# Will this change to a Trainium2 kernel pass its check?

The kernel runs 3 model parts in a row (switch, bloom560, glmedge) on the 8 cores of one Trainium2 chip. It is written with Tile and Bass and kept as a source tree under src/, which a build step joins into one file. The check builds it, runs it in the instruction-level simulator with the race detector on, and compares the outputs with a reference. The source before the change passes.

## The change

~~~diff
--- a/src/bloom560/attention.py
+++ b/src/bloom560/attention.py
@@ -1,6 +1,7 @@
 from src.bloom560.qkv import K, Q, TURNED, V, Projection
 from src.common.arena import BF
 from src.common.kernel import ACTF, ALU
+from src.common.warm import warm
 PHASES = ((0, 0), (1, 0), (0, 1), (1, 1))
 SLOTS = 4
 ALL = (slice(0, 128), slice(2, 130))
@@ -130,14 +131,15 @@
     one.project(K)
     one.project(Q)
     one.project(V)
-    beside(phases[0], None, steps={3: one.turn})
+    idle = lambda bank: (lambda: warm(k, bank, 1))
+    beside(phases[0], None, steps={0: idle(7), 1: idle(7), 2: idle(7), 3: one.turn})
     def keys():
         two.project(K, one.ticks[K])
         k.pe.wait(k.nc.sync, k.pe.n)
         loads()
-    beside(phases[1], phases[0], tail=(keys, lambda: two.project(Q, one.ticks[V])))
+    beside(phases[1], phases[0], steps={i: idle(7) for i in range(4)}, tail=(keys, lambda: two.project(Q, one.ticks[V])))
     free = lambda: [(k.act, t["sent", 0])]
-    beside(phases[2], phases[1], steps={1: lambda: two.project(V, free()), 2: two.turn})
+    beside(phases[2], phases[1], steps={0: idle(6), 1: lambda: two.project(V, free()), 2: two.turn})
     beside(phases[3], phases[2])
     beside(None, phases[3])
 
--- a/src/bloom560/sections.py
+++ b/src/bloom560/sections.py
@@ -11,12 +11,12 @@
         k, "bloom_norm",
         pe="ps comb back_in ident z2 vrows wraw2 ba2 wext2 bx2 zeros",
         act="ps y0b mv2 z2t",
-        dve="ps y0b st2 mv2 z2 cols bias2 qa2 qb2 ka2 kb2 v2",
+        dve="y0b st2 mv2 z2 cols bias2 qa2 qb2 ka2 kb2 v2",
     ):
         prepare.biases(k)
         warm(k, 6, 6)
         front.norm(k, *combine.combine(k))
-        finished(k, k.dve, "z2t")
+        finished(k, k.dve, "z2t", "ps")
         prepare.pad(k)
 def attend(k):
     with section(
@@ -39,7 +39,7 @@
         k, "bloom_mlp",
         pe="ps zeros ones brow2 ident y0b got2 wo2 z3 h3t hid2 y1b odd3h " + " ".join(f"wu2_{i} wd2_{i}" for i in range(8)),
         act="ps mv2 shift2 z3 h3t gm2f bm2f hid2 cols y1b r3",
-        dve="ps st2 mv2 shift2 z3 h3t gm2f bm2f y1b junk3 r3 odd3 odd3r odd3h strip3 own3 g3 g3f w3g w3u",
+        dve="st2 mv2 shift2 z3 h3t gm2f bm2f y1b junk3 r3 odd3 odd3r odd3h strip3 own3 g3 g3f w3u",
     ):
         late = load.load_down(k, (6, 7))
         gain = glm_load.load_gain(k)
@@ -57,6 +57,6 @@
         glm_mlp.fold(k, loaded, "up", range(4))
         done = mlp.down(k, gelu, late)
         glm_front.turn(k, *glm_front.round_rows(k, done))
-        finished(k, k.dve, "x4own")
+        finished(k, k.dve, "x4own", "ps", "w3g")
         glm_mlp.fold(k, loaded, "up", range(4, 8))
 
~~~

## Review

The diff adds warm calls on banks 7 and 6 inside the attention phases and moves ps and w3g from the dve list to finished. This look opens src/bloom560/attention.py around the hunk: which PSUM banks do the phases use, and when does beside run a step?

~~~text
$ cat -n src/bloom560/attention.py | sed -n '1,80p'
1	from src.bloom560.qkv import K, Q, TURNED, V, Projection
2	from src.common.arena import BF
3	from src.common.kernel import ACTF, ALU
4	PHASES = ((0, 0), (1, 0), (0, 1), (1, 1))
5	SLOTS = 4
6	ALL = (slice(0, 128), slice(2, 130))
7	OWN = (slice(0, 64), slice(63, 127))
8	SUM = (64, 127)
9	class Phase:
10	    def __init__(self, k, x, t, projections):
11	        self.k, self.x, self.t, self.projections = k, x, t, projections
12	        self.h, self.c = PHASES[x]
13	        self.q, self.key = (k.a.qb2, k.a.kb2) if self.h else (k.a.qa2, k.a.ka2)
14	        self.tiles, self.keys = range(4 * self.c, 4 * self.c + 4), range(4 * self.c + 4)
15	    def wait_for(self, *what):
16	        for projection in self.projections[: self.c + 1]:
17	            for m in what:
18	                for counter, tick in projection.ticks[m]:
19	                    counter.wait(self.k.nc.tensor, tick)
20	    def slot(self):
21	        s = self.t["s1"]
22	        self.t["s1"] += 1
23	        if ("read", s - 2) in self.t:
24	            counter, tick = self.t["read", s - 2]
25	            counter.wait(self.k.nc.tensor, tick)
26	        return s, self.k.a.bank(2 * (s % 2), 2)
27	    def score(self, i):
28	        k, a, nc = self.k, self.k.a, self.k.nc
29	        if i == self.tiles[0]:
30	            self.wait_for(Q, K)
31	        n, (s, out) = 128 * i + 128, self.slot()
32	        for x in range(0, n, 512):
33	            last = nc.tensor.matmul(out[:, x : min(n, x + 512)], self.q[:, 128 * i : 128 * i + 128], self.key[:, x : min(n, x + 512)], start=True, stop=True)
34	        k.pe.wait(nc.vector, k.pe(last))
35	        self.t["read", s] = k.dve, k.dve(nc.vector.tensor_tensor_reduce(
36	            out=out[:, 0:n], in0=out[:, 0:n], in1=a.alibi2[:, self.h, 1024 - n : 1024], scale=-1.0, scalar=3.0e38,
37	            op0=ALU.add, op1=ALU.min, accum_out=a.negm2[:, self.h, i : i + 1],
38	        ))
39	    def terms(self):
40	        a, v, h, dve = self.k.a, self.k.nc.vector, self.h, self.k.dve
41	        own = slice(self.tiles[0], self.tiles[-1] + 1)
42	        dve.wait(v, dve.n)
43	        dve.wait(v, dve(v.tensor_tensor(a.negm2[:, h, own], a.negm2[:, h, own], a.slr2[:, h, own], op=ALU.subtract)))
44	        dve.wait(v, dve(v.tensor_copy(a.cc2[:, h, own, 0], a.negm2[:, h, own])))
45	        self.t["terms", self.x] = dve(v.tensor_tensor(a.cc2[:, h, own, 1], a.negm2[:, h, own], a.cc2[:, h, own, 0], op=ALU.subtract))
46	    def rows(self):
47	        k, a, nc = self.k, self.k.a, self.k.nc
48	        k.dve.wait(nc.tensor, self.t["terms", self.x])
49	        s, out = self.slot()
50	        for i in self.tiles:
51	            last = nc.tensor.matmul(out[0:2, 128 * (i % 4) : 128 * (i % 4) + 128], a.cc2[:, self.h, i, :], a.ident[:], start=True, stop=True)
52	        k.pe.wait(nc.scalar, k.pe(last))
53	        at = 0 if self.h else 64
54	        tick = k.act(nc.scalar.copy(self.q[at : at + 2, 512 * self.c : 512 * self.c + 512], out[0:2, 0:512]))
55	        self.t["read", s] = k.act, tick
56	        self.t["rows", self.x] = tick
57	    def weigh(self, j):
58	        k, a, nc, t, c = self.k, self.k.a, self.k.nc, self.t, self.c
59	        s = t["s2"]
60	        t["s2"] += 1
61	        lo = max(128 * j, 512 * c)
62	        n = 512 * c + 512 - lo
63	        if j == 0:
64	            self.wait_for(TURNED)
65	            k.act.wait(nc.tensor, t["rows", self.x])
66	        if s >= 2:
67	            k.act.wait(nc.tensor, t["exp", s - 2])
68	        out, diagonal = a.bank(4 + s % 2)[:, 0:n], 128 * j >= 512 * c
69	        last = nc.tensor.matmul(out, self.key[:, 128 * j : 128 * j + 128], self.q[:, lo : lo + n], start=True, stop=not diagonal)
70	        if diagonal:
71	            last = nc.tensor.matmul(out[:, 0:128], a.ident[:], a.future[:], start=False, stop=True)
72	        k.pe.wait(nc.scalar, k.pe(last))
73	        if s >= SLOTS:
74	            k.pe.wait(nc.scalar, t["mix", s - SLOTS])
75	        t["exp", s] = k.act(nc.scalar.activation(a.pt2[:, s % SLOTS, 0:n], out, ACTF.Exp, bias=a.slr2[:, self.h, j : j + 1]))
76	        self.t[self.x, j] = s
77	    def mix(self, j):
78	        k, a, nc, t, c = self.k, self.k.a, self.k.nc, self.t, self.c
79	        s, first = t[self.x, j], max(j, 4 * c)
80	        if j == 0 and self.x >= 2:
~~~

Lines 20 to 76 show score and rows using bank(2*(s%2),2) and weigh using bank(4+s%2); when beside runs a step was not shown, as the output stopped at line 80. This look continues from line 77: which banks do mix and the later stages use, and when are steps called?

~~~text
$ cat -n src/bloom560/attention.py | sed -n '77,150p'
77	    def mix(self, j):
78	        k, a, nc, t, c = self.k, self.k.a, self.k.nc, self.t, self.c
79	        s, first = t[self.x, j], max(j, 4 * c)
80	        if j == 0 and self.x >= 2:
81	            k.act.wait(nc.tensor, t["sent", self.x - 2])
82	        k.act.wait(nc.tensor, t["exp", s])
83	        for i in range(first, 4 * c + 4):
84	            out = a.bank(6 + self.x % 2)[:, 128 * (i - 4 * c) : 128 * (i - 4 * c) + 128]
85	            p = a.pt2[:, s % SLOTS, 128 * (i - first) : 128 * (i - first) + 128]
86	            last = nc.tensor.matmul(out, p, a.v2[:, j, ALL[self.h]], start=j == 0 and i == first, stop=i == j, skip_group_check=True)
87	        t["mix", s] = t["mixed", self.x] = k.pe(last)
88	    def finish(self):
89	        k, a, nc, v, dve, bank = self.k, self.k.a, self.k.nc, self.k.nc.vector, self.k.dve, 6 + self.x % 2
90	        out = a.bank(bank).rearrange("p (u e) -> p u e", u=4)
91	        k.pe.wait(v, self.t["mixed", self.x])
92	        dve.wait(v, dve(v.reciprocal(a.rec2[:, 0:4], out[:, :, SUM[self.h]])))
93	        dve.wait(nc.tensor, dve(v.tensor_tensor(a.nat2[:], out[:, :, OWN[self.h]], a.rec2[:, 0:4].unsqueeze(2).broadcast_to([128, 4, 64]), op=ALU.mult)))
94	        turned = a.bank(bank, dtype=BF)[0:64, 0:512]
95	        for u in range(4):
96	            last = nc.tensor.transpose(turned[:, 128 * u : 128 * u + 128], a.nat2[:, u, :], a.ident[:])
97	        k.pe.wait(nc.scalar, k.pe(last))
98	        mix = a.mix2[64 * self.h : 64 * self.h + 64, :, 64 * self.c : 64 * self.c + 64].rearrange("p s (b j) -> p b s j", b=2)
99	        self.t["sent", self.x] = k.act(nc.scalar.copy(mix, turned.rearrange("p (b s j) -> p b s j", b=2, s=8)))
100	def beside(one, two, steps={}, tail=()):
101	    todo = [] if two is None else list(two.keys)
102	    behind = None
103	    for i in range(4):
104	        if one is not None:
105	            one.score(one.tiles[i])
106	        for _ in range(-(-len(todo) // (4 - i))):
107	            j = todo.pop(0)
108	            two.weigh(j)
109	            if behind is not None:
110	                two.mix(behind)
111	            behind = j
112	        if i in steps:
113	            steps[i]()
114	    if one is not None:
115	        one.terms()
116	    if tail:
117	        tail[0]()
118	    if two is not None:
119	        two.mix(behind)
120	    if one is not None:
121	        one.rows()
122	    if tail:
123	        tail[1]()
124	    if two is not None:
125	        two.finish()
126	def attention(k, loads):
127	    t = {"s1": 0, "s2": 0}
128	    one, two = Projection(k, 0, (0, 1, 3, 5)), Projection(k, 1, (3, 1, 6, 6))
129	    phases = [Phase(k, x, t, (one, two)) for x in range(4)]
130	    one.project(K)
131	    one.project(Q)
132	    one.project(V)
133	    beside(phases[0], None, steps={3: one.turn})
134	    def keys():
135	        two.project(K, one.ticks[K])
136	        k.pe.wait(k.nc.sync, k.pe.n)
137	        loads()
138	    beside(phases[1], phases[0], tail=(keys, lambda: two.project(Q, one.ticks[V])))
139	    free = lambda: [(k.act, t["sent", 0])]
140	    beside(phases[2], phases[1], steps={1: lambda: two.project(V, free()), 2: two.turn})
141	    beside(phases[3], phases[2])
142	    beside(None, phases[3])
~~~

Line 84 puts mix in bank 6 + x % 2; lines 112 and 113 run a step after score and the weighs. Hazards: warm on bank 6 before sent 0 (line 99), warm on bank 7 over Projection banks (line 128), and the ps and w3g release. What does warm write, wait for and count?

~~~text
$ grep -rnE 'def warm|warm\(|zeros|def finished|finished\(' src
src/bloom560/sections.py:12:        pe="ps comb back_in ident z2 vrows wraw2 ba2 wext2 bx2 zeros",
src/bloom560/sections.py:17:        warm(k, 6, 6)
src/bloom560/sections.py:19:        finished(k, k.dve, "z2t")
src/bloom560/sections.py:24:        pe="ps ident wqkv2 zall2_0 zall2_1 vt2 qa2 qb2 ka2 kb2 cc2 future pt2 v2 nat2 zeros",
src/bloom560/sections.py:34:        warm(k, 3, 16)
src/bloom560/sections.py:40:        pe="ps zeros ones brow2 ident y0b got2 wo2 z3 h3t hid2 y1b odd3h " + " ".join(f"wu2_{i} wd2_{i}" for i in range(8)),
src/bloom560/sections.py:46:        warm(k, 2, 12)
src/bloom560/sections.py:60:        finished(k, k.dve, "x4own")
src/bloom560/load.py:3:def load_qkv(k, zeros):
src/bloom560/load.py:5:    k.pool.wait(k.nc.sync, zeros)
src/switch/experts.py:37:def down(k, hid, zeros):
src/switch/experts.py:39:    k.pool.wait(nc.tensor, zeros)
src/switch/sections.py:22:            zeros = k.pool(nc.gpsimd.memset(tile[:], 0.0))
src/switch/sections.py:52:        k.pool.wait(nc.vector, zeros)
src/switch/sections.py:69:        attention.attention(k, {"ready": ready, "zeros": zeros, "bias": got_b})
src/switch/sections.py:74:        pe="ps ident selg compact xo got1 wo1 sel h1 rhl zeros",
src/switch/sections.py:80:        warm(k, 6, 12)
src/switch/sections.py:86:        pe="ps sent_in compact hc w_e_gate w_e_up hid1 w_e_down expand eo zeros",
src/switch/sections.py:92:        warm(k, 5, 12)
src/switch/attention.py:84:    u.k.pool.wait(nc.vector, ticks["zeros"])
src/common/warm.py:1:def warm(k, bank, n):
src/common/warm.py:3:        k.nc.tensor.matmul(k.a.bank(bank), k.a.zeros[:, 0:128], k.a.zeros[:], start=True, stop=True)
src/common/order.py:16:def finished(k, counter, *names):
src/common/constants.py:15:    ("zeros", [512], BF),
src/common/constants.py:17:ALL = "ident flip future below blocks ones zeros count pos16 row16 counti"
src/common/constants.py:24:    for tile in (a.flip, a.future, a.below, a.blocks, a.zeros):
src/glmedge/sections.py:7:        pe="ps w3g w3u x4 own3 y1b hid3 wd3 zeros",
src/glmedge/sections.py:12:        warm(k, 7, 12)
src/glmedge/sections.py:15:    with section(k, "glm_sum", pe="ps ident parts3 zeros", act="ps y2b"):
src/glmedge/sections.py:16:        warm(k, 0, 12)
~~~

The grep shows the matmul of src/common/warm.py line 3 writing a full bank from zeros, with line 2 not shown, and finished at src/common/order.py line 16. The Projection banks come next: does src/bloom560/qkv.py place project or turn in bank 6 or 7, and which ticks does wait_for see?

~~~text
$ cat -n src/bloom560/qkv.py | sed -n '1,80p'
1	from src.bloom560.config import KIN
2	from src.common.arena import BF
3	from src.common.kernel import ACTF, ALU, chain
4	Q, K, V, TURNED = range(4)
5	class Projection:
6	    def __init__(self, k, c, banks):
7	        self.k, self.c, self.banks, self.ticks = k, c, banks, {}
8	    def project(self, m, free=()):
9	        k, a, c, nc, v, s = self.k, self.k.a, self.c, self.k.nc, self.k.nc.vector, self.k.nc.scalar
10	        z = (a.zall2_1 if c else a.zall2_0)[:].rearrange("p r k (b j) -> p k b r j", b=2)
11	        for counter, tick in free:
12	            counter.wait(nc.tensor, tick)
13	        cols, bank, head_a, head_b = slice(512 * c, 512 * c + 512), a.bank(self.banks[m]), slice(0, 64), slice(64, 128)
14	        k.pe.wait(s, k.pe(chain(nc, bank.rearrange("p (b r j) -> p b r j", b=2, r=8), ((a.wqkv2[:, i, m, :], z[:, i, :, :, :]) for i in range(KIN)))))
15	        if m == V:
16	            self.ticks[V] = [(k.act, k.act(s.activation(a.vt2[:, cols], bank, ACTF.Identity, bias=a.bias2[:, 2:3])))]
17	            return
18	        k.pe.wait(v, k.pe.n)
19	        tile_a, tile_b, scale, bias_a = (a.ka2, a.kb2, 1.0, a.bias2[:, 1:2]) if m == K else (a.qa2, a.qb2, 0.125, a.bias2[:, 3:4])
20	        one = k.act(s.activation(tile_a[head_a, cols], bank[head_a, :], ACTF.Identity, bias=bias_a[head_a, :], scale=scale))
21	        two = k.dve(v.tensor_scalar(tile_b[head_b, cols], bank[head_b, :], a.bias2[head_b, m : m + 1], scale, op0=ALU.add, op1=ALU.mult))
22	        self.ticks[m] = [(k.act, one), (k.dve, two)]
23	    def turn(self):
24	        k, a, c, nc = self.k, self.k.a, self.c, self.k.nc
25	        k.act.wait(nc.tensor, self.ticks[V][0][1])
26	        vt = a.bank(self.banks[TURNED], dtype=BF)[:, 0:512]
27	        for i in range(4):
28	            last = nc.tensor.transpose(vt[:, 128 * i : 128 * i + 128], a.vt2[:, 512 * c + 128 * i : 512 * c + 128 * i + 128], a.ident[:])
29	        k.pe.wait(nc.scalar, k.pe(last))
30	        out = a.v2[:, 4 * c : 4 * c + 4, :].rearrange("p i (h e) -> p i h e", h=2)[:, :, :, 0:64]
31	        self.ticks[TURNED] = [(k.act, k.act(nc.scalar.copy(out, vt.rearrange("p (i h e) -> p i h e", i=4, h=2))))]
~~~

The grep placed finished in src/common/order.py at line 16, and the diff moves ps and w3g from the dve list into it. What do section and finished do with a counter and a tile name, and where does a release fall?

~~~text
$ cat -n src/common/order.py | sed -n '1,60p'
1	from contextlib import contextmanager
2	class Counter:
3	    def __init__(self, tc, name, engine):
4	        self.sem, self.engine, self.n = tc.alloc_semaphore(name), engine, 0
5	        self.seen = {}
6	    def __call__(self, ins, by=1):
7	        ins.then_inc(self.sem, by)
8	        self.n += by
9	        return self.n
10	    def wait(self, engine, tick):
11	        if tick > self.seen.get(engine, 0):
12	            engine.wait_ge(self.sem, tick)
13	            self.seen[engine] = tick
14	    def reset(self):
15	        self.n, self.seen = 0, {}
16	def finished(k, counter, *names):
17	    k.early.setdefault((counter.sem, counter.n), []).extend(getattr(k.a, x)[:] for x in names)
18	@contextmanager
19	def section(k, name, **uses):
20	    counters = dict(pe=k.pe, act=k.act, dve=k.dve, pool=k.pool)
21	    for c in counters.values():
22	        c.reset()
23	    k.stream.reset()
24	    k.early, done = {}, {}
25	    with k.tc.tile_critical(name=name, done=done):
26	        yield
27	        for which, names in uses.items():
28	            c = counters[which]
29	            assert c.n, (name, which)
30	            done.setdefault((c.sem, c.n), []).extend(getattr(k.a, x)[:] for x in names.split())
31	        for key, tensors in (*k.early.items(), *k.stream.done.items()):
32	            done.setdefault(key, []).extend(tensors)
~~~

qkv.py line 16 gives the ACT tick of V, line 31 that of TURNED; order.py lines 17 to 32 key a release to the counter value at the finished line. Line 128 puts two.V and two.TURNED in bank 6, with no bank 7. Where in lib/concourse is the race detector?

~~~text
$ grep -rnE '[Rr]ace.?(detect|condition)|class .*[Rr]ace|RaceError|data race' lib/concourse
(library or docs, not printed)
~~~

The sections.py hunks come next: order.py line 17 takes the counter value at the finished line. What runs after finished in bloom_norm and bloom_mlp, and which accesses of ps and w3g remain there?

~~~text
$ cat -n src/bloom560/sections.py | sed -n '1,64p'
1	from src.bloom560 import attention, front, load, mlp, outproj, prepare
2	from src.common.norm import LN_EXP
3	from src.common.order import finished, section
4	from src.common.warm import warm
5	from src.glmedge import front as glm_front
6	from src.glmedge import load as glm_load
7	from src.glmedge import mlp as glm_mlp
8	from src.switch import combine
9	def begin(k):
10	    with section(
11	        k, "bloom_norm",
12	        pe="ps comb back_in ident z2 vrows wraw2 ba2 wext2 bx2 zeros",
13	        act="ps y0b mv2 z2t",
14	        dve="ps y0b st2 mv2 z2 cols bias2 qa2 qb2 ka2 kb2 v2",
15	    ):
16	        prepare.biases(k)
17	        warm(k, 6, 6)
18	        front.norm(k, *combine.combine(k))
19	        finished(k, k.dve, "z2t")
20	        prepare.pad(k)
21	def attend(k):
22	    with section(
23	        k, "bloom_attention",
24	        pe="ps ident wqkv2 zall2_0 zall2_1 vt2 qa2 qb2 ka2 kb2 cc2 future pt2 v2 nat2 zeros",
25	        act="ps bias2 qa2 ka2 qb2 vt2 v2 slr2 pt2 mix2",
26	        dve="ps bias2 qb2 kb2 alibi2 negm2 slr2 cc2 rec2 nat2",
27	        pool="strip3 odd3",
28	    ):
29	        glm_front.constants(k)
30	        def loads():
31	            load.load_up(k, (2, 7))
32	            load.load_row_biases(k)
33	            load.load_down(k, range(2, 6))
34	        warm(k, 3, 16)
35	        attention.attention(k, loads)
36	def feed(k):
37	    nc = k.nc
38	    with section(
39	        k, "bloom_mlp",
40	        pe="ps zeros ones brow2 ident y0b got2 wo2 z3 h3t hid2 y1b odd3h " + " ".join(f"wu2_{i} wd2_{i}" for i in range(8)),
41	        act="ps mv2 shift2 z3 h3t gm2f bm2f hid2 cols y1b r3",
42	        dve="ps st2 mv2 shift2 z3 h3t gm2f bm2f y1b junk3 r3 odd3 odd3r odd3h strip3 own3 g3 g3f w3g w3u",
43	    ):
44	        late = load.load_down(k, (6, 7))
45	        gain = glm_load.load_gain(k)
46	        warm(k, 2, 12)
47	        ticks = outproj.project(k)
48	        k.pe.wait(nc.sync, ticks[1])
49	        loaded = glm_load.load_gate_up(k) | {"g": gain}
50	        ready = outproj.norm(k, ticks)
51	        glm_front.own_rows(k)
52	        gelu = mlp.up(k, ready)
53	        k.pe.wait(nc.sync, k.pe.n)
54	        glm_load.load_down(k)
55	        nc.scalar.preload_act_table_set(LN_EXP)
56	        glm_mlp.fold(k, loaded, "gate", range(8))
57	        glm_mlp.fold(k, loaded, "up", range(4))
58	        done = mlp.down(k, gelu, late)
59	        glm_front.turn(k, *glm_front.round_rows(k, done))
60	        finished(k, k.dve, "x4own")
61	        glm_mlp.fold(k, loaded, "up", range(4, 8))
~~~

The grep showed lines 1 and 3 of src/common/warm.py and left line 2 open. Does line 2 or a later one wait on a counter or raise one, which could order the bank 6 write after t sent 0 of attention.py line 99?

~~~text
$ cat -n src/common/warm.py | sed -n '1,10p'
1	def warm(k, bank, n):
2	    for _ in range(n):
3	        k.nc.tensor.matmul(k.a.bank(bank), k.a.zeros[:, 0:128], k.a.zeros[:], start=True, stop=True)
~~~

warm.py lines 1 to 3 hold no wait and no counter, so bank 6 is open against sent 0; sections.py lines 20 and 61 run pad and fold after finished. Which lines of src name w3g and w3u, and where are pad and fold?

~~~text
$ grep -rnE 'w3g|w3u|def fold|def pad|def biases' src
src/bloom560/sections.py:42:        dve="ps st2 mv2 shift2 z3 h3t gm2f bm2f y1b junk3 r3 odd3 odd3r odd3h strip3 own3 g3 g3f w3g w3u",
src/bloom560/prepare.py:10:def pad(k):
src/bloom560/prepare.py:48:def biases(k):
src/switch/qkv.py:12:def fold_gain(k, got, gain, mats):
src/glmedge/sections.py:7:        pe="ps w3g w3u x4 own3 y1b hid3 wd3 zeros",
src/glmedge/mlp.py:4:def fold(k, loaded, name, tiles):
src/glmedge/mlp.py:12:    w = a.w3g if name == "gate" else a.w3u
src/glmedge/mlp.py:24:        for i, w in enumerate((a.w3g, a.w3u)):
src/glmedge/plan.py:3:    **stack(WO2, ("w3g", [2, 8, 768], BF), ("w3u", [2, 8, 768], BF), end=A0 + 22_016),
src/glmedge/load.py:6:    for name, tile in (("gate", a.w3g), ("up", a.w3u)):
~~~

The detector grep named lib/concourse/race_detector.pyi, exception classes at lines 41 to 54 and RaceDetector at line 112. What do those lines say of two engines in one PSUM bank without a semaphore between them?

~~~text
$ cat -n lib/concourse/race_detector.pyi | sed -n '1,60p'
(library or docs, not printed)
~~~

race_detector.pyi lines 44 to 49 report two engines in one bank and quadrant when nothing orders them; w3g is named in src/glmedge/mlp.py at line 12, fold at line 4. Does fold for "up" touch ps or w3g after finished, and on which engines?

~~~text
$ cat -n src/glmedge/mlp.py | sed -n '1,35p'
1	from src.common.kernel import ACTF, ALU
2	from src.glmedge.config import FT, KT
3	BANKS = (0, 1, 2, 7)
4	def fold(k, loaded, name, tiles):
5	    a, v, dve = k.a, k.nc.vector, k.dve
6	    if "g" in loaded:
7	        for ticket in loaded.pop("g"):
8	            v.wait_ge(*ticket)
9	        dve.wait(v, dve(v.tensor_copy(a.g3f[:], a.g3[:])))
10	    for ticket in loaded.pop(name, ()):
11	        v.wait_ge(*ticket)
12	    w = a.w3g if name == "gate" else a.w3u
13	    for t in tiles:
14	        last = v.tensor_scalar_mul(w[:, 0, t, :], w[:, 0, t, :], a.g3f[:, 0, t : t + 1])
15	    dve.wait(v, dve(last))
16	    for t in tiles:
17	        last = v.scalar_tensor_tensor(w[:, 0, t, :], w[:, 1, t, :], a.g3f[:, 1, t : t + 1], w[:, 0, t, :], op0=ALU.mult, op1=ALU.add)
18	    dve(last)
19	def gate_up(k):
20	    nc, a, pe, v, s, dve, act = k.nc, k.a, k.pe, k.nc.vector, k.nc.scalar, k.dve, k.act
21	    hid = a.hid3[:].rearrange("p m t -> p (m t)")
22	    ticks = []
23	    for first, n in ((0, 4), (4, 2)):
24	        for i, w in enumerate((a.w3g, a.w3u)):
25	            for m in range(first, first + n):
26	                out = a.bank(3 + 2 * i + first // 4)[:, 128 * (m % 4) : 128 * (m % 4) + 128]
27	                for t in range(KT):
28	                    last = nc.tensor.matmul(out, w[:, 0, t, 128 * m : 128 * m + 128], a.x4[:, :, t, :], start=t == 0, stop=t == KT - 1)
29	            tick = pe(last)
30	            pe.wait(v if i else s, tick)
31	            lo, hi = 128 * first, 128 * (first + n)
32	            if i == 0:
33	                gate = act(s.activation(a.gate3[:, lo:hi], a.bank(3 + first // 4)[:, 0 : hi - lo], ACTF.Silu))
34	            else:
35	                act.wait(v, gate)
~~~

The grep placed pad at src/bloom560/prepare.py line 10 and biases at line 48, and sections.py line 20 runs pad after finished. Does pad read or write a PSUM bank after the release of ps in bloom_norm, or does biases alone do so?

~~~text
$ cat -n src/bloom560/prepare.py | sed -n '1,70p'
1	from src.bloom560.config import BIG, KIN
2	from src.common import columns
3	from src.common.arena import BF
4	from src.common.kernel import ACTF, ALU
5	def zero(k):
6	    a, g = k.a, k.nc.gpsimd
7	    for tile in (a.gx2, a.bx2):
8	        g.memset(tile[:], 0.0)
9	    return k.pool(g.memset(a.wext2[:, :, 4:6, :], 0.0))
10	def pad(k):
11	    a, v = k.a, k.nc.vector
12	    for tile, rows in ((a.qa2, slice(64, 128)), (a.qb2, slice(0, 64)), (a.ka2, slice(64, 128)), (a.kb2, slice(0, 64))):
13	        tick = k.dve(v.memset(tile[rows, :], 0.0))
14	    k.dve.wait(v, tick)
15	    v.memset(a.ka2[64:66, :], 1.0)
16	    v.memset(a.kb2[0:2, :], 1.0)
17	    k.dve(v.memset(a.v2[:, :, 64::65], 1.0))
18	def alongside(k):
19	    a, g, v, s, pool, dve, act = k.a, k.nc.gpsimd, k.nc.vector, k.nc.scalar, k.pool, k.dve, k.act
20	    ints = a.alibi2[:, 1, :].bitcast(a.counti.dtype)
21	    pool.wait(v, pool(g.iota(ints, pattern=[[1, 1024]], base=-896, channel_multiplier=-1)))
22	    dve.wait(v, dve(v.tensor_scalar_mul(a.alibi2[:, 0, :], ints, a.slope2[:, 0:1])))
23	    yield
24	    scaled = dve(v.tensor_scalar_mul(a.alibi2[:, 1, :], ints, a.slope2[:, 1:2]))
25	    pool.wait(v, pool(g.iota(a.counti[:, 0:8], pattern=[[128, 8]], base=0, channel_multiplier=1)))
26	    for h in range(2):
27	        v.tensor_scalar_mul(a.slr2[:, h, :], a.counti[:, 0:8], a.slope2[:, h : h + 1])
28	    yield
29	    dve.wait(g, scaled)
30	    for h in range(2):
31	        out = a.alibi2[:, h, :]
32	        last = g.affine_select(out=out, in_=out, pattern=[[-1, 1024]], compare_op=ALU.is_ge, fill=-BIG, base=896, channel_multiplier=1)
33	    pool(last)
34	    for f, b in ((a.ga2f, a.ga2), (a.gx2f, a.gx2), (a.gm2f, a.gm2)):
35	        v.tensor_copy(f[:], b[:])
36	    cast = dve(v.tensor_copy(a.bm2f[:], a.bm2[:]))
37	    dve.wait(s, cast)
38	    dve.wait(v, cast)
39	    scaled = None
40	    for t in range(KIN + 1):
41	        if scaled is not None:
42	            act.wait(v, scaled)
43	            out = a.wqkv2[0:43, t - 1, :, :]
44	            dve(v.scalar_tensor_tensor(out, a.wext2[0:43, :, t - 1, :], a.gx2f[0:43, t - 1 : t], out, op0=ALU.mult, op1=ALU.add))
45	        if t < KIN:
46	            scaled = act(s.activation(a.wqkv2[:, t, :, :], a.wraw2[:, :, t, :], ACTF.Copy, scale=a.ga2f[:, t : t + 1]))
47	        yield
48	def biases(k):
49	    nc, a, v, pe, dve = k.nc, k.a, k.nc.vector, k.pe, k.dve
50	    pe.wait(v, pe(columns.turn(k, a.bank(7))))
51	    cols = dve(v.tensor_copy(a.cols[:], a.bank(7).bitcast(BF)[:, 0 : columns.NT]))
52	    dve.wait(nc.tensor, cols)
53	    for m in range(3):
54	        out = a.bank(7)[:, m : m + 1]
55	        for t in range(KIN):
56	            nc.tensor.matmul(out, a.wraw2[:, m, t, :], a.ba2[:, t : t + 1], start=t == 0, stop=False)
57	        for t in range(KIN):
58	            last = nc.tensor.matmul(out, a.wext2[0:43, m, t, :], a.bx2[0:43, t : t + 1], start=False, stop=t == KIN - 1)
59	    pe.wait(v, pe(last))
60	    dve.wait(v, cols)
61	    at = columns.AT["bloom560_b_q"]
62	    dve.wait(v, dve(v.tensor_tensor(a.bias2[:, 0:3], a.bank(7)[:, 0:3], a.cols[:, at : at + 3], op=ALU.add)))
63	    dve(v.tensor_scalar(a.bias2[:, 3:4], a.bias2[:, 0:1], 0.125, None, op0=ALU.mult))
~~~

The last result closes both releases: pad (prepare.py 10 to 17) only memsets SBUF tiles on DVE, and fold "up" (mlp.py 12 to 18) touches w3u and g3f. Bank 7 is closed by attention.py 84 and 128. Bank 6 stays open: no wait read there covers sent 0. Does the detector report it on the changed kernel?

## Verdict

1. The change adds matmuls of warm to bank 7 in the first two beside runs and to bank 6 at step 0 of the third, and releases ps and w3g earlier for DVE.
2. Releases: order.py 17 keys them to k.dve.n. After finished, pad (prepare.py 10-17) memsets SBUF tiles; fold "up" (mlp.py 12-18) touches w3u and g3f. Both are closed.
3. Bank 7: score and rows use banks 0-3 (attention.py 26), weigh 4-5 (68), projections 0, 1, 3, 5 and 3, 1, 6, 6 (128). Mix of phase 1 enters bank 7 in the third beside, on the same engine as warm. Closed.
4. Bank 6: finish of phase 0 (88-99) ends the second beside. PE transposes into bank 6, then ACT copies it out as sent 0. Before the change the next writer, two.project(V) at step 1, came behind a wait that covers sent 0: that of mix(0) of phase 1 for its exp tick (82), which leaves the one asked for through free (139-140, qkv.py 11-12) nothing to add.
5. Now warm writes bank 6 at step 0, ahead of that wait, and warm.py 1-3 has no wait. Before it PE runs score and weigh(0): their waits are Q, K and TURNED ticks, a DVE read of score, rows 1 and exp 2, all issued before sent 0.
6. So nothing orders the PE write after the ACT read in bank 6. race_detector.pyi 44-49 names this a PSUM bank conflict. This risk weighs most, and it likely fires as a data race.

Forecast: data race.

## The check

~~~text
tile_stack_switch_bloom560_glmedge.py: 38 modules, 1522 lines
E   concourse.bass_interp.WorkerRaceCondition: Worker process crashed during simulation: 1 (exit code 1), 2 (exit code 1), 3 (exit code 1), 4 (exit code 1), 5 (exit code 1), 6 (exit code 1), 7 (exit code 1), 8 (exit code 1)
E   Worker 1 raised bass_rust.PsumBankConflict: PSUM bank conflict (core 0): PE WRITE(ps) and the earlier Activation READ(ps) both use PSUM bank 6, partitions 0-31, and nothing orders them: the earlier instruction is Activation instruction #100 and engine PE is only synchronized with Activation instructions through #99. Two engines may not access one 2048-byte PSUM bank within the same 32-partition quadrant at the same time, reads included and whether or not their bytes overlap (here partitions 0-63 on Activation and 0-127 on PE): the bank is one single-ported RAM per partition and the hardware does not arbitrate. On trn2 the NEFF runs to completion and NRT reports TRAINIUM_NC_ERROR_TYPE_PSUM_COLLISION (NRT_EXEC_COMPLETED_WITH_ERR, code 1004), a colliding read can return corrupted data and a colliding Activation or DVE write is mostly dropped; measured for every pairing of a PE write, an Activation read or write and a DVE read or write in one block, clean across quadrants and across banks. Order the two with a semaphore wait, or put them on different banks. (neuron-cc's scheduler fen
E   Prior Instruction I-1948 : ACT TensorCopy wait:S[pe]>=116 out=[dt.bfloat16@timed_kernel/mix2_204_set:[[1024, 64], [32, 2], [128, 8], [1, 32]]] in=[dt.bfloat16@ps_set+6144:[[8192, 64], [1, 512]]]  update:S[act]++1 layer=timed_kernel
E   Current Instruction I-1958 :  PE Matmult out=[dt.float32@ps_set+3072:[[4096, 128], [1, 512]]] in=[dt.bfloat16@timed_kernel/zeros_106_set:[[512, 128], [1, 512]], dt.bfloat16@timed_kernel/zeros_106_set:[[512, 128], [1, 128]]] start_tensor_calc=True stop_tensor_calc=True tile_size=(128, 128) tile_position=(0, 0)  layer=timed_kernel
E   Prior READ AP: PhysicalAccessPattern(ap=[[8192, 64], [1, 512]], offset=6144, dtype=dt.bfloat16, dynamic_ap_info=None, memref='ps', memsetref='ps_set', shape_register=None, bass_ap=None)
E   Current WRITE AP: PhysicalAccessPattern(ap=[[4096, 128], [1, 512]], offset=3072, dtype=dt.float32, dynamic_ap_info=None, memref='ps', memsetref='ps_set', shape_register=None, bass_ap=None)
E   Prior Instruction Traceback:
E     File "test_sim_stack_switch_bloom560_glmedge.py", line 1161, in test_tile_stack_switch_bloom560_glmedge
E       _rtest()
E     File "test_sim_stack_switch_bloom560_glmedge.py", line 867, in test_tile_stack_switch_bloom560_glmedge
E       _ret = tile_stack_switch_bloom560_glmedge_kernel(tc, ins, outs)
E     File "src/main.py:29, in tile_stack_switch_bloom560_glmedge_kernel
E       schedule__run(k)
E     File "src/schedule.py:17, in schedule__run
E       bloom560_sections__attend(k)
E     File "src/bloom560/sections.py:35, in bloom560_sections__attend
E       bloom560_attention__attention(k, loads)
E     File "src/bloom560/attention.py:140, in bloom560_attention__attention
E       bloom560_attention__beside(phases[1], phases[0], steps={i: idle(7) for i in range(4)}, tail=(keys, lambda: two.project(bloom560_qkv__Q, one.ticks[bloom560_qkv__V])))
E     File "src/bloom560/attention.py:126, in bloom560_attention__beside
E       two.finish()
E     File "src/bloom560/attention.py:100, in finish
E       self.t["sent", self.x] = k.act(nc.scalar.copy(mix, turned.rearrange("p (b s j) -> p b s j", b=2, s=8)))
E   Current Instruction Traceback:
E     File "test_sim_stack_switch_bloom560_glmedge.py", line 1161, in test_tile_stack_switch_bloom560_glmedge
E       _rtest()
E     File "test_sim_stack_switch_bloom560_glmedge.py", line 867, in test_tile_stack_switch_bloom560_glmedge
E       _ret = tile_stack_switch_bloom560_glmedge_kernel(tc, ins, outs)
E     File "src/main.py:29, in tile_stack_switch_bloom560_glmedge_kernel
E       schedule__run(k)
E     File "src/schedule.py:17, in schedule__run
E       bloom560_sections__attend(k)
E     File "src/bloom560/sections.py:35, in bloom560_sections__attend
E       bloom560_attention__attention(k, loads)
E     File "src/bloom560/attention.py:142, in bloom560_attention__attention
E       bloom560_attention__beside(phases[2], phases[1], steps={0: idle(6), 1: lambda: two.project(bloom560_qkv__V, free()), 2: two.turn})
E     File "src/bloom560/attention.py:114, in bloom560_attention__beside
E       steps[i]()
E     File "src/bloom560/attention.py:134, in <lambda>
E       idle = lambda bank: (lambda: common_warm__warm(k, bank, 1))
E     File "src/common/warm.py:3, in common_warm__warm
E       k.nc.tensor.matmul(k.a.bank(bank), k.a.zeros[:, 0:128], k.a.zeros[:], start=True, stop=True)
E   (The other workers' errors are in this exception's `raised`, and on stderr.)
1 failed
~~~

## Finding the cause

The run answered yes: the detector reports the bank 6 PE write of warm.py line 3 against the ACT read at attention.py line 100 (sent), PE synchronized through ACT #99 where #100 is needed. Within the third beside, bank 7 has no use before mix(0) of phase 1 at step 1; the earlier idle(7) writes are on PE too. Does step 0 pass with bank 7?

The message names a PsumBankConflict in bank 6 on core 0: a PE Matmult writes it while the earlier ACT TensorCopy, Activation instruction #100, reads it, and PE is synchronized with ACT only through #99. The reader is the copy at attention.py line 100 in finish of phase 0, called at the end of the second beside (line 126). The writer is idle(6) at step 0 of the third beside (line 142), through warm.py line 3, which has no wait. A wait that covers sent 0 comes one step later, in mix(0) of phase 1, ahead of two.project(V). Bank 7 is free at step 0: beside calls mix(0) of phase 1, which opens bank 7, first at step 1, on PE as well, and the score, rows, weigh and projection banks do not include 7.

~~~diff
--- a/src/bloom560/attention.py
+++ b/src/bloom560/attention.py
@@ -139,7 +139,7 @@
         loads()
     beside(phases[1], phases[0], steps={i: idle(7) for i in range(4)}, tail=(keys, lambda: two.project(Q, one.ticks[V])))
     free = lambda: [(k.act, t["sent", 0])]
-    beside(phases[2], phases[1], steps={0: idle(6), 1: lambda: two.project(V, free()), 2: two.turn})
+    beside(phases[2], phases[1], steps={0: idle(7), 1: lambda: two.project(V, free()), 2: two.turn})
     beside(phases[3], phases[2])
     beside(None, phases[3])
 
~~~

The check likely passes: the warm matmul keeps its place at step 0 without a new wait, bank 6 is next written by two.project(V) behind a wait that covers sent 0, and mix(0) of phase 1 overwrites the zeros in bank 7 with start=True on the same engine.

~~~text
tile_stack_switch_bloom560_glmedge.py: 38 modules, 1522 lines
Relative error of output 0 in the simulator: 4.050e-03
Relative error of output 1 in the simulator: 6.750e-03
Relative error of output 2 in the simulator: 8.001e-03
1 passed
~~~

## Why

In src/bloom560/attention.py, finish of phase 0 ends with an ACT copy that reads PSUM bank 6 and yields the tick t["sent", 0]. The change put idle(6) at step 0 of the third beside, so the matmul of warm, which src/common/warm.py issues without a wait, wrote bank 6 on PE. A wait that covers that tick came at step 1, in mix(0) of phase 1, ahead of two.project(V). The changed kernel stopped with PsumBankConflict: PE was synchronized with Activation instructions through #99, and the read was #100. Changing only idle(6) to idle(7) at that step made the check pass, with the other hunks kept.

In these runs a PE write to bank 6 issued after the sent copy of phase 0 and ahead of a wait that covers its tick failed, while two.project(V) writing bank 6 behind such a wait held.

Read before the verdict: src/bloom560/attention.py:1-80, src/bloom560/attention.py:77-150, src/bloom560/qkv.py:1-80, src/common/order.py:1-60, src/bloom560/sections.py:1-64, src/common/warm.py:1-10, lib/concourse/race_detector.pyi:1-60, src/glmedge/mlp.py:1-35, src/bloom560/prepare.py:1-70.
